# Will this change to a Trainium2 kernel pass its check?

The kernel runs 4 model parts in a row (lintf, samvit, mingru, tinystar) on the 8 cores of one Trainium2 chip. It is written with Tile and Bass and kept as a source tree under src/, which a build step joins into one file. The check builds it, runs it in the instruction-level simulator with the race detector on, and compares the outputs with a reference. The source before the change passes.

## The change

~~~diff
--- a/src/common/exchange.py
+++ b/src/common/exchange.py
@@ -49,7 +49,7 @@
         for m in flat(ready):
             pool.wait_ge(m.sem, m.count)
         for gathered, mine in pieces:
-            pool.remote_dma(gathered[:, rank, :], mine, remote_sem=arrived, local_sem=sent, pid=first.pnc, routing_id=first.rid, dma_engine_mask=mask)
+            pool.remote_dma(gathered[rank], mine, remote_sem=arrived, local_sem=sent, pid=first.pnc, routing_id=first.rid, dma_engine_mask=mask)
         own = len(pieces) * bin(mask).count("1")
         if rank:
             pool.nop().then_inc(arrived, len(pieces) * TO_FIRST)
--- a/src/common/outputs.py
+++ b/src/common/outputs.py
@@ -1,8 +1,4 @@
-def by_rank(p, out, gathered):
-    p.nc.sync.dma_start(out=out.rearrange("(r p) f -> p r f", p=128), in_=gathered)
-def by_fours(p, out, gathered, first, count, at):
-    rows = out.rearrange("(m r j) f -> m j r f", r=8, j=4)
-    mine = gathered.rearrange("(m j) r f -> m j r f", j=4)
-    for j in range(4):
-        p.nc.sync.dma_start(out=rows[first : first + count, j, :, :], in_=mine[at : at + count, j, :, :])
+def copy(p, out, gathered, run):
+    long = lambda x: x.rearrange("(a b) f -> a (b f)", b=run)
+    p.nc.sync.dma_start(out=long(out), in_=long(gathered))
 
--- a/src/common/slots.py
+++ b/src/common/slots.py
@@ -11,7 +11,11 @@
     ("t.shares", (96, 8, 96), BF16),
     ("t.all", (96, 8, 96), BF16),
 ])
-OUTPUTS = {"y0": (128, 8, 512), "y1": (64, 8, 768), "y2": (40, 8, 512)}
+OUTPUTS = {"y0": (1024, 512), "y1": (512, 768), "y2": (320, 512)}
 def gathered(p):
-    return {n: p.nc.dram_tensor("gathered_" + n, list(s), BF16)[:, :, :] for n, s in OUTPUTS.items()}
+    return {n: p.nc.dram_tensor("gathered_" + n, list(s), BF16)[:, :] for n, s in OUTPUTS.items()}
+def by_rank(gathered):
+    return gathered.rearrange("(r p) f -> r p f", r=8)
+def by_fours(gathered):
+    return gathered.rearrange("(m r j) f -> r m j f", r=8, j=4)
 
--- a/src/schedule.py
+++ b/src/schedule.py
@@ -7,6 +7,7 @@
 from src.lintf import mix as l_mix
 from src.lintf import mlp as l_mlp
 from src.lintf import plan as l_plan
+from src.mingru import config as m_config
 from src.mingru import loads as m_loads
 from src.mingru import mlp as m_mlp
 from src.mingru import plan as m_plan
@@ -67,7 +68,7 @@
             p.stream.through("s.down1", after=heads.here)
             s_mlp.early(p, mT)
             part = s_mlp.stage(p, heads)
-            exchange.to_first(p, "y0", [(p.gathered["y0"], t("l.pair")[:, 1, :])], None)
+            exchange.to_first(p, "y0", [(slots.by_rank(p.gathered["y0"]), t("l.pair")[:, 1, :])], None)
             halves = exchange.scatter(p, "halves", t("s.halves"), t("s.part"), part, "R (m S j) c -> S (R m j) c", m=4, j=4)
             p.stream.through("m.gate", after=halves.here)
             p.act.engine.preload_act_table(FN.Silu)
@@ -86,19 +87,20 @@
             t_query.prepare(p)
             p.stream.through("t.vn")
             q, k, v = t_query.stage(p, y2)
-            exchange.to_first(p, "y1y2", [(p.gathered["y1"], t("m.y1")), (p.gathered["y2"], t("m.y2"))], [y1, y2])
+            exchange.to_first(p, "y1y2", [(slots.by_fours(p.gathered["y1"]), t("m.y1")), (slots.by_fours(p.gathered["y2"]), t("m.y2"))], [y1, y2])
             mT = t_attend.stage(p, q, k, v)
+            p.stream.hold(mT)
             h2 = t_mlp.project(p, mT)
             h2s = exchange.gather(p, "h2s", t("t.h2s"), t("t.h2T").rearrange("p k r -> p (k r)"), h2)
             warm.spin(p, 6, 10)
-            p.stream.hold(h2s.here)
             part = t_mlp.stage(p, h2s)
             shares = exchange.scatter(p, "shares", t("t.shares"), t("t.part"), part, "R p (S c) -> S p R c")
             exchange.gather(p, "all", t("t.all"), t("t.y"), t_total.stage(p, shares))
         with tc.If(core == 0):
-            outputs.by_rank(p, p.outs[0], p.gathered["y0"])
-            outputs.by_fours(p, p.outs[1], p.gathered["y1"], 0, 16, 0)
-            outputs.by_fours(p, p.outs[2], p.gathered["y2"], 7, 3, 0)
-            outputs.by_fours(p, p.outs[2], p.gathered["y2"], 0, 7, 3)
+            outputs.copy(p, p.outs[0], p.gathered["y0"], 8)
+            outputs.copy(p, p.outs[1], p.gathered["y1"], 4)
+            n = 8 * m_config.CRIT
+            outputs.copy(p, p.outs[2][m_config.LENGTH - n :, :], p.gathered["y2"][:n, :], 3)
+            outputs.copy(p, p.outs[2][: m_config.LENGTH - n, :], p.gathered["y2"][n:, :], 7)
         nc.scalar.dma_start(out=p.outs[3], in_=t("t.all").rearrange("p s c -> p (s c)"))
 
~~~

## Review

The diff alters the DRAM layout of the gathered outputs, the rank-0 copies and the place of the stream hold in src/schedule.py. How does src/schedule.py import and order the stages before the change, up to line 80?

~~~text
$ cat -n src/schedule.py | sed -n '1,80p'
1	from contextlib import ExitStack
2	from src.common import consts, exchange, outputs, slots, warm
3	from src.common.isa import ALU, FN
4	from src.common.program import Program
5	from src.lintf import attend as l_attend
6	from src.lintf import loads as l_loads
7	from src.lintf import mix as l_mix
8	from src.lintf import mlp as l_mlp
9	from src.lintf import plan as l_plan
10	from src.mingru import loads as m_loads
11	from src.mingru import mlp as m_mlp
12	from src.mingru import plan as m_plan
13	from src.mingru import scan as m_scan
14	from src.mingru import windows as m_windows
15	from src.samvit import attend as s_attend
16	from src.samvit import loads as s_loads
17	from src.samvit import mlp as s_mlp
18	from src.samvit import plan as s_plan
19	from src.samvit import scores as s_scores
20	from src.tinystar import attend as t_attend
21	from src.tinystar import keys as t_keys
22	from src.tinystar import loads as t_loads
23	from src.tinystar import mlp as t_mlp
24	from src.tinystar import plan as t_plan
25	from src.tinystar import query as t_query
26	from src.tinystar import total as t_total
27	PLAN = [*consts.PLAN, *slots.PLAN, *l_plan.PLAN, *s_plan.PLAN, *m_plan.PLAN, *t_plan.PLAN]
28	def fill(p, core):
29	    first, second = s_loads.batches(p, core)
30	    m_own, m_late = m_loads.batches(p)
31	    vec, kn, vn, t_first, t_late = t_loads.batches(p, core)
32	    small, gates, wo = m_own[:1], m_own[1:4], m_own[4:]
33	    gate, up, down = m_late
34	    for batches in (first, second, gates, [kn], small, [vec], [gate, up], wo, [down], t_first, [vn], t_late):
35	        p.stream.add(batches)
36	def ahead(p):
37	    ready = m_scan.ahead(p)
38	    t_query.ahead(p)
39	    p.dve.after(p.stream.mark("t.vec")).tensor_scalar(p.t("t.eighth"), p.t("t.rows")[0:2, :], 0.125, None, ALU.mult)
40	    return ready
41	def run(tc, ins, outs):
42	    with ExitStack() as stack, tc.manual_schedule():
43	        p = Program(tc, ins, outs, PLAN, stack)
44	        t, nc = p.t, p.nc
45	        p.stream.add(l_loads.batches(p))
46	        side = nc.vector.snap(nc.vector.partition_id() // 4)
47	        p.gathered = slots.gathered(p)
48	        with p.section("stack"):
49	            p.stream.through("l.rows2")
50	            core = nc.sync.partition_id()
51	            fill(p, core)
52	            consts.make(p)
53	            nc.gpsimd.remote_dma_hostgen_rebase()
54	            k, mine = l_attend.stage(p)
55	            states = exchange.gather(p, "states", t("l.states"), t("l.mine").rearrange("p j f -> p (j f)"), mine)
56	            p.stream.through("s.rows", after=states.here)
57	            y = l_mlp.stage(p, l_mix.stage(p, k, states))
58	            s_attend.ahead(p)
59	            s_attend.prepare(p)
60	            warm.spin(p, 0, 6)
61	            rows = exchange.swap(p, "rows", t("l.pair")[:, 0, :], t("l.pair")[:, 1, :], y)
62	            p.stream.through("s.far", after=rows.here)
63	            qk, v = s_attend.stage(p, side, [y, rows.there])
64	            folds = m_windows.prepare(p)
65	            mT = s_scores.stage(p, qk, v)
66	            heads = exchange.swap(p, "heads", t("s.other"), t("s.mT").rearrange("p j r -> p (j r)"), mT)
67	            p.stream.through("s.down1", after=heads.here)
68	            s_mlp.early(p, mT)
69	            part = s_mlp.stage(p, heads)
70	            exchange.to_first(p, "y0", [(p.gathered["y0"], t("l.pair")[:, 1, :])], None)
71	            halves = exchange.scatter(p, "halves", t("s.halves"), t("s.part"), part, "R (m S j) c -> S (R m j) c", m=4, j=4)
72	            p.stream.through("m.gate", after=halves.here)
73	            p.act.engine.preload_act_table(FN.Silu)
74	            piece, y1 = m_windows.stage(p, folds, halves.there)
75	            pieces = exchange.gather(p, "pieces", t("m.pieces"), t("m.piece").rearrange("p k r -> p (k r)"), piece)
76	            p.stream.through("m.wo", after=pieces.here)
77	            ready = ahead(p)
78	            t_keys.turn(p, range(0, 12), (4, 5, 6, 7), t_keys.double(p))
79	            warm.spin(p, 1, 4)
80	            g = m_scan.stage(p, pieces, ready)
~~~

The diff moves the hold from h2s.here to mT and changes the destination of remote_dma in src/common/exchange.py. Which semaphores, waits and queues do to_first, gather and scatter set in that file?

~~~text
$ cat -n src/common/exchange.py | sed -n '1,80p'
1	from concourse.libnrt import CoreAddress, get_dma_mask_from_physical, logical_to_physical_core_id
2	from concourse.replica_groups import get_cc_xor_peer_info
3	from src.common.isa import GROUP
4	from src.common.lanes import Mark
5	CORES_PER_NODE = 128
6	TO_FIRST = 4 * 16 + 4 * 8
7	class Sent:
8	    def __init__(self, here, there):
9	        self.here, self.there = here, there
10	def _semaphores(p, name):
11	    return [p.tc.alloc_semaphore(f"{name}_{end}", fresh=True) for end in ("in", "out")]
12	def _track(p, arrived, n, dst, sent, m, src):
13	    p.foreign += [(arrived, n, dst), (sent, m, src)]
14	    return Sent(Mark(sent, m), Mark(arrived, n))
15	def flat(marks):
16	    if isinstance(marks, (list, tuple)):
17	        return [m for part in marks for m in flat(part)]
18	    return [] if marks is None else [marks]
19	def _broadcast(p, name, dst, src, ready, **how):
20	    arrived, sent = _semaphores(p, name)
21	    pool, last = p.nc.gpsimd, flat(ready)
22	    p.pool.after(last[:-1])
23	    if not p.entered:
24	        how["bir_kernel_barrier"], p.entered = GROUP, True
25	    trigger = pool.remote_dma_broadcast_einops(dst, src, remote_sem=arrived, local_sem=sent, **how)
26	    if last:
27	        trigger.wait_op(last[-1].sem, last[-1].count, "sem-ge")
28	    return _track(p, arrived, trigger.ins.remote_sem_inc(), dst, sent, pool.remote_dma_broadcast_local_sem_inc, src)
29	def gather(p, name, every, mine, ready):
30	    return _broadcast(p, name, every, mine, ready, repeat="R p f -> S p R f")
31	def scatter(p, name, out, mine, ready, pattern="R p S f -> S p R f", **sizes):
32	    return _broadcast(p, name, out, mine, ready, rearrange=pattern, sizes=sizes or None)
33	def swap(p, name, theirs, mine, ready):
34	    arrived, sent = _semaphores(p, name)
35	    pool = p.nc.gpsimd
36	    for arm in pool.switch_core_id(n=CORES_PER_NODE):
37	        peer = get_cc_xor_peer_info(arm.logical, 4)
38	        pool.wait_ge(ready.sem, ready.count)
39	        pool.remote_dma(theirs, mine, remote_sem=arrived, local_sem=sent, pid=peer.peer_pid, routing_id=peer.peer_routing_id, dma_engine_mask=peer.peer_dma_mask)
40	    n = bin(peer.peer_dma_mask).count("1")
41	    return _track(p, arrived, n, theirs, sent, n, mine)
42	def to_first(p, name, pieces, ready):
43	    arrived, sent = _semaphores(p, name)
44	    pool = p.nc.gpsimd
45	    for arm in pool.switch_core_id(n=CORES_PER_NODE):
46	        rank = arm.logical % 8
47	        here, there = (logical_to_physical_core_id(k) for k in (arm.logical, arm.logical - rank))
48	        first, mask = CoreAddress.from_physical(there), get_dma_mask_from_physical(here, there)
49	        for m in flat(ready):
50	            pool.wait_ge(m.sem, m.count)
51	        for gathered, mine in pieces:
52	            pool.remote_dma(gathered[:, rank, :], mine, remote_sem=arrived, local_sem=sent, pid=first.pnc, routing_id=first.rid, dma_engine_mask=mask)
53	        own = len(pieces) * bin(mask).count("1")
54	        if rank:
55	            pool.nop().then_inc(arrived, len(pieces) * TO_FIRST)
56	        if own < len(pieces) * 16:
57	            pool.nop().then_inc(sent, len(pieces) * 16 - own)
58	    for gathered, mine in pieces:
59	        p.foreign += [(arrived, len(pieces) * TO_FIRST, gathered), (sent, len(pieces) * 16, mine)]
~~~

Lines 42 to 59 show that to_first passes a destination and a source to remote_dma and counts semaphores by the mask, the rank, the number of pieces and the constant TO_FIRST. Hazards so far: a three-dimensional by_fours destination against a two-dimensional source, the DRAM handover to the final copies, and the moved hold. Where does lib/concourse define remote_dma?

~~~text
$ grep -rnE 'def remote_dma\b|def _remote_dma|def remote_dma\(|def nop\(|def rearrange\(|def _split_remote' lib/concourse
(library or docs, not printed)
~~~

The moved stream hold is open. Where in src are hold, through, mark and foreign defined and used?

~~~text
$ grep -rnE 'def hold|\.hold\(|def through|\.through\(|foreign|\.held|def add\(|class Stream|class Program|class Mark' src
src/tinystar/query.py:39:    p.stream.through("t.down", after=hT)
src/samvit/mlp.py:47:    p.stream.through("t.vec", after=h2[0])
src/samvit/attend.py:50:    p.stream.through("s.up2", after=hT[0])
src/schedule.py:49:            p.stream.through("l.rows2")
src/schedule.py:56:            p.stream.through("s.rows", after=states.here)
src/schedule.py:62:            p.stream.through("s.far", after=rows.here)
src/schedule.py:67:            p.stream.through("s.down1", after=heads.here)
src/schedule.py:72:            p.stream.through("m.gate", after=halves.here)
src/schedule.py:76:            p.stream.through("m.wo", after=pieces.here)
src/schedule.py:82:            p.stream.through("m.down", after=trail.here)
src/schedule.py:87:            p.stream.through("t.vn")
src/schedule.py:94:            p.stream.hold(h2s.here)
src/common/stream.py:9:class Stream:
src/common/stream.py:17:    def add(self, batches):
src/common/stream.py:19:    def through(self, name, after=None):
src/common/stream.py:20:        self.hold(after)
src/common/stream.py:26:    def hold(self, mark):
src/common/lanes.py:2:class Mark:
src/common/exchange.py:13:    p.foreign += [(arrived, n, dst), (sent, m, src)]
src/common/exchange.py:59:        p.foreign += [(arrived, len(pieces) * TO_FIRST, gathered), (sent, len(pieces) * 16, mine)]
src/common/program.py:8:class Program:
src/common/program.py:34:            self.foreign = []
src/common/program.py:37:            for sem, count, ap in self.foreign:
src/mingru/mlp.py:32:    p.stream.through("t.wv", after=h2)
src/lintf/mlp.py:30:    p.stream.through("s.wv", after=h2[0])
~~~

The grep placed remote_dma in lib/concourse/tile.py at line 1108 and in bass_core_rust.pyi at line 242, and the stream in src/common/stream.py. What does hold wait on, and what lies behind the wait in the sync queue?

~~~text
$ cat -n src/common/stream.py | sed -n '1,60p'
1	from src.common.isa import F32
2	from src.common.lanes import Mark
3	RING = 32
4	IN_FLIGHT = 4_000_000
5	LARGE = 60_000
6	class Batch:
7	    def __init__(self, name, loads, queue="sync"):
8	        self.name, self.loads, self.queue = name, loads, queue
9	class Stream:
10	    def __init__(self, program):
11	        self.nc = program.nc
12	        self.ring = [program.tc.alloc_semaphore(f"load{i}") for i in range(RING)]
13	        self.order, self.issued = [], 0
14	        self.begin()
15	    def begin(self):
16	        self.count, self.live, self.done, self.flying = [0] * RING, {}, [], []
17	    def add(self, batches):
18	        self.order += batches
19	    def through(self, name, after=None):
20	        self.hold(after)
21	        while True:
22	            batch = self.order.pop(0)
23	            self.issue(batch)
24	            if batch.name == name:
25	                return
26	    def hold(self, mark):
27	        if mark is not None:
28	            self.nc.sync.wait_ge(mark.sem, mark.count)
29	    def issue(self, batch):
30	        large = size_of(batch.loads[0][0]) >= LARGE
31	        groups = [[load] for load in batch.loads] if large else [batch.loads]
32	        self.live[batch.name] = [self.load(group, getattr(self.nc, batch.queue)) for group in groups]
33	    def load(self, loads, engine):
34	        slot = self.issued % RING
35	        self.issued += 1
36	        if self.count[slot]:
37	            engine.wait_ge(self.ring[slot], self.count[slot])
38	        self.count[slot] += 16 * len(loads)
39	        mark = Mark(self.ring[slot], self.count[slot])
40	        if engine is self.nc.sync:
41	            self.make_room(sum(size_of(dst) for dst, _ in loads), mark)
42	        for dst, src in loads:
43	            engine.dma_start(out=dst, in_=src).then_inc(self.ring[slot], 16)
44	        self.done += [(mark, dst) for dst, _ in loads]
45	        return mark
46	    def make_room(self, size, mark):
47	        while self.flying and sum(n for n, _ in self.flying) + size > IN_FLIGHT:
48	            _, oldest = self.flying.pop(0)
49	            self.nc.sync.wait_ge(oldest.sem, oldest.count)
50	        self.flying.append((size, mark))
51	    def mark(self, *names):
52	        return [self.live.get(n) for n in names]
53	    def finish(self, done):
54	        for mark, ap in self.done:
55	            t = ap.tensor
56	            done.setdefault((mark.sem, mark.count), []).append(t[tuple(slice(None) for _ in t.shape)])
57	def size_of(ap):
58	    n = 4 if ap.dtype == F32 else 2
59	    for k in ap.shape:
60	        n *= k
~~~

The grep placed the definition of Program in src/common/program.py, with foreign reset at line 34 and read at line 37. How does the section close and order the foreign accesses before the final copies?

~~~text
$ cat -n src/common/program.py | sed -n '1,60p'
1	from contextlib import contextmanager
2	from src.common.arena import Arena
3	from src.common.lanes import EPOCH, Lane
4	from src.common.stream import Stream
5	class Bank:
6	    def __init__(self, ap):
7	        self.ap, self.free = ap, None
8	class Program:
9	    def __init__(self, tc, ins, outs, plan, stack):
10	        self.tc, self.nc = tc, tc.nc
11	        nc = tc.nc
12	        self.ins = {k: v[tuple(slice(None) for _ in v.shape)] for k, v in ins.items()}
13	        self.outs = [v[:, :] for v in outs]
14	        engines = dict(pe=nc.tensor, act=nc.scalar, dve=nc.vector, pool=nc.gpsimd)
15	        self.lanes = {k: Lane(k, e, tc.alloc_semaphore("lane_" + k)) for k, e in engines.items()}
16	        self.pe, self.act, self.dve, self.pool = (self.lanes[k] for k in engines)
17	        self.arena = Arena(tc, plan, stack)
18	        self.pairs = self.arena.pairs
19	        self.bank = [Bank(self.pairs[i // 2][:, i % 2, :]) for i in range(8)]
20	        self.stream = Stream(self)
21	        self.entered = False
22	    def t(self, name):
23	        return self.arena.ap(name)
24	    @contextmanager
25	    def section(self, name):
26	        done = {}
27	        EPOCH[0] += 1
28	        with self.tc.tile_critical(name=name, done=done):
29	            for lane in self.lanes.values():
30	                lane.begin()
31	            for bank in self.bank:
32	                bank.free = None
33	            self.stream.begin()
34	            self.foreign = []
35	            yield
36	            self.stream.finish(done)
37	            for sem, count, ap in self.foreign:
38	                done.setdefault((sem, count), []).append(whole(ap))
39	            for lane in self.lanes.values():
40	                assert lane.covered, f"{name}: the last instructions of {lane.name} raise nothing"
41	                if lane.count:
42	                    done.setdefault((lane.sem, lane.count), []).extend(whole(a) for a in lane.touched.values())
43	def whole(ap):
44	    t = ap.tensor
45	    return t[tuple(slice(None) for _ in t.shape)]
~~~

The grep named lib/concourse/tile.py line 1108 as the Tile wrapper of remote_dma. Does it check that destination and source have the same shape?

~~~text
$ cat -n lib/concourse/tile.py | sed -n '1100,1165p'
(library or docs, not printed)
~~~

tile.py line 1108 asserts no equal shapes. The diff reads CRIT and LENGTH from src/mingru/config, which no printed line has yet shown. Where are these set and used in src, and does every import of that module take the same form?

~~~text
$ grep -rnE 'CRIT\b|LENGTH\b|m_config|mingru.config|mingru import config' src
src/mingru/windows.py:5:from src.mingru import config as C
src/mingru/windows.py:10:    p.pool.tensor_copy(t("m.order")[:, 0 : C.CRIT], ident[:N, C.REST : C.ROWS])
src/mingru/windows.py:11:    return p.pool.tensor_copy(t("m.order")[:, C.CRIT : C.ROWS], ident[:N, 0 : C.REST])
src/mingru/config.py:5:CRIT, REST = 12, 28
src/mingru/config.py:6:ROWS = CRIT + REST
src/mingru/config.py:7:LENGTH = 320
src/mingru/mlp.py:8:from src.mingru import config as C
src/mingru/loads.py:3:from src.mingru import config as C
src/mingru/scan.py:4:from src.mingru import config as C
src/mingru/scan.py:11:    f, u, y = (p.bank[b].ap[:, 0 : C.LENGTH] for b in (4, 5, 6))
src/mingru/scan.py:23:    for dst, first, n in ((slice(0, C.CRIT), 8 * C.REST, C.CRIT), (slice(C.CRIT, C.ROWS), 0, C.REST)):
~~~

The config grep gave CRIT 12 and LENGTH 320, so n is 96, and the two y2 copies are cut into 32 runs of 3 rows and 32 runs of 7 rows. Lines 26 to 28 of stream.py show hold reads mark.sem and mark.count, so a list would fail. What is mT in src/tinystar/attend.py, a Mark or a list?

~~~text
$ cat -n src/tinystar/attend.py | sed -n '26,80p'
26	def weights(p, g, m):
27	    t, bank = p.t, p.bank[2 + 2 * g]
28	    dst = bf16(bank)[:, 0:768].rearrange("p (j r) -> p j r", j=6)
29	    for j in range(6):
30	        lane = p.pe.after(m, bank.free)
31	        a = (j // 2) * 128
32	        k = (lane if j == 5 else lane.quiet).transpose(dst[:, j, :], t("t.pr")[:, g, j % 2, a : a + 128], t("ident"))
33	    bank.free = p.dve.after(k).tensor_copy(t("t.prT")[:, g, :, :], dst)
34	    return bank.free
35	def values(p, g, m, v):
36	    t, out = p.t, p.bank[MIX].ap[:, 64 * g : 64 * g + 64]
37	    for j in range(6):
38	        n = 128 if j < 5 else 65
39	        for s in range(C.PER_GROUP):
40	            b, rows = C.PER_GROUP * g + s, slice(C.PAD * s, C.PAD * s + C.PAD)
41	            lane = p.pe.after(m, p.stream.mark("t.vn"), v if j == 5 else None, p.bank[MIX].free)
42	            last = j == 5 and s == 3
43	            r = (lane if last else lane.quiet).matmul(out[rows, :], t("t.prT")[:n, g, j, rows], t("t.vn")[:n, b, j, :], start=j == 0, stop=j == 5)
44	    return r
45	def collected(p, m, inv):
46	    t, bank = p.t, p.bank[0]
47	    src = p.bank[MIX].ap[:, 0:192].rearrange("p (g e) -> p g e", g=3)
48	    d = p.dve.after(m, inv).tensor_tensor(t("t.mix"), src, t("t.inv").rearrange("p (g a) -> p g a", a=1).to_broadcast([128, 3, 64]), ALU.mult)
49	    p.bank[MIX].free = d
50	    dst = bf16(bank)[0:64, 0:384]
51	    for g in range(C.GROUPS):
52	        lane = p.pe.after(d, bank.free)
53	        k = (lane if g == 2 else lane.quiet).transpose(dst[:, 128 * g : 128 * g + 128], t("t.mix")[:, g, :], t("ident"))
54	    by_seq = dst.rearrange("p (b r) -> p b r", r=C.PAD)
55	    for par in range(2):
56	        d = p.dve.after(k).tensor_copy(t("t.mT")[64 * par : 64 * par + 64, :, :], by_seq[:, :, 6 * par : 6 * par + 6].rearrange("p b j -> p j b"))
57	    bank.free = d
58	    return d
59	def stage(p, q, k, v):
60	    groups = range(C.GROUPS)
61	    raw = [scores(p, g, q, k) for g in groups]
62	    new = new_values(p, v)
63	    tops = [highest(p, g, raw[g]) for g in groups]
64	    marks = [raised(p, g, tops[g]) for g in groups]
65	    values_ = [keep_values(p, new[0])]
66	    by_keys = [weights(p, 0, marks[0])]
67	    values_.append(keep_values(p, new[1]))
68	    for g in groups:
69	        if g < 2:
70	            by_keys.append(weights(p, g + 1, marks[g + 1]))
71	        m = values(p, g, by_keys[g], values_)
72	    early(p)
73	    d = p.dve.after(marks[-1]).tensor_reduce(p.t("t.inv"), p.t("t.tot"), X, ALU.add)
74	    return collected(p, m, p.dve.after(d).reciprocal(p.t("t.inv"), p.t("t.inv")))
~~~

collected (attend.py lines 55 to 58) returns the Mark of the second DVE tensor_copy into t.mT, so hold gets one Mark. Program.section opens tile_critical with a done map (line 28) and fills the map after the body (lines 36 to 42): the final copies read DRAM tensors made by nc.dram_tensor and the order comes from the done map. Which pages of docs describe tile_critical and done?

~~~text
$ grep -rnE 'tile_critical|done=' docs
(library or docs, not printed)
~~~

The grep pointed to the Critical sections part of docs/trainium-docs/programming-models/02-tile.md, lines 118 to 160. What orders a reader after the section with its done map?

~~~text
$ cat -n docs/trainium-docs/programming-models/02-tile.md | sed -n '114,176p'
(library or docs, not printed)
~~~

The critical-section page, lines 147 to 153, says that with done= code after the section waits for a listed tile's value if it depends on how the body used that tile. Open: the shape rule of remote_dma. The diff rewrites OUTPUTS, gathered, by_rank and by_fours, and m.y1 and m.y2 are the sources of the y1y2 sends. Where in src are these names used, declared and written?

~~~text
$ grep -rnE 'OUTPUTS|gathered|by_rank|by_fours|m\.y1|m\.y2|slots\.|outputs\.' src
src/tinystar/query.py:32:    x = t("m.y2")[:B, :]
src/tinystar/residual.py:13:        for a, b in ((t("m.y2")[:B, cols], t("ident")[:B, :B]), bias):
src/schedule.py:27:PLAN = [*consts.PLAN, *slots.PLAN, *l_plan.PLAN, *s_plan.PLAN, *m_plan.PLAN, *t_plan.PLAN]
src/schedule.py:47:        p.gathered = slots.gathered(p)
src/schedule.py:70:            exchange.to_first(p, "y0", [(p.gathered["y0"], t("l.pair")[:, 1, :])], None)
src/schedule.py:89:            exchange.to_first(p, "y1y2", [(p.gathered["y1"], t("m.y1")), (p.gathered["y2"], t("m.y2"))], [y1, y2])
src/schedule.py:99:            outputs.by_rank(p, p.outs[0], p.gathered["y0"])
src/schedule.py:100:            outputs.by_fours(p, p.outs[1], p.gathered["y1"], 0, 16, 0)
src/schedule.py:101:            outputs.by_fours(p, p.outs[2], p.gathered["y2"], 7, 3, 0)
src/schedule.py:102:            outputs.by_fours(p, p.outs[2], p.gathered["y2"], 0, 7, 3)
src/common/slots.py:14:OUTPUTS = {"y0": (128, 8, 512), "y1": (64, 8, 768), "y2": (40, 8, 512)}
src/common/slots.py:15:def gathered(p):
src/common/slots.py:16:    return {n: p.nc.dram_tensor("gathered_" + n, list(s), BF16)[:, :, :] for n, s in OUTPUTS.items()}
src/common/outputs.py:1:def by_rank(p, out, gathered):
src/common/outputs.py:2:    p.nc.sync.dma_start(out=out.rearrange("(r p) f -> p r f", p=128), in_=gathered)
src/common/outputs.py:3:def by_fours(p, out, gathered, first, count, at):
src/common/outputs.py:5:    mine = gathered.rearrange("(m j) r f -> m j r f", j=4)
src/common/exchange.py:51:        for gathered, mine in pieces:
src/common/exchange.py:52:            pool.remote_dma(gathered[:, rank, :], mine, remote_sem=arrived, local_sem=sent, pid=first.pnc, routing_id=first.rid, dma_engine_mask=mask)
src/common/exchange.py:58:    for gathered, mine in pieces:
src/common/exchange.py:59:        p.foreign += [(arrived, len(pieces) * TO_FIRST, gathered), (sent, len(pieces) * 16, mine)]
src/mingru/windows.py:18:    y = p.dve.after(a).tensor_copy(t("m.y1")[:, 0:512], low.ap[:N, :])
src/mingru/windows.py:23:    xn = p.dve.after(y, s, p.stream.mark("m.vec")).scalar_tensor_tensor(t("m.xn"), t("m.y1")[:, 0:512], root, t("m.ga"), ALU.mult, ALU.mult)
src/mingru/windows.py:24:    c = p.act.after(c).copy(t("m.y1")[:, 512:768], high.ap[:N, 0:256])
src/mingru/mlp.py:16:    chain(p, residual(p), [(t("m.order"), t("m.y1")[:, 0:512]), bias_row(p, t("m.rows"), 0, ALL, C.ROWS)], p.bank[RESIDUAL].free, part="first")
src/mingru/mlp.py:45:    return p.dve.after(m).tensor_copy(t("m.y2"), residual(p))
src/mingru/plan.py:25:    *pack("act", 0, (A, T), [("m.y1", (64, 768), BF16)]),
src/mingru/plan.py:45:        ("m.y2", (40, 512), BF16),
~~~

The src grep shows the diff replaces each use of the old views, and plan.py lines 25 and 45 give m.y1 64 by 768 and m.y2 40 by 512. The m.y1 three-dimensional destination stays open. All other hazards named are worked through on read lines. Does the check accept the changed kernel?

## Verdict

1. The change lays gathered y0 and y1 in output row order and gathered y2 in the same kind of rows with output rows 224 to 319 first, replaces the final copies by long-row ones, and moves the sync hold from h2s.here to mT.
2. Values: y0 row is r, p. y1 and y2 rows are m, r, j, the order outputs.py built before. config.py gives CRIT 12 and LENGTH 320, so n = 8 * 12 = 96; 96 rows divide by 3 and 320 - 96 = 224 by 7. Rows 0 to 95 go to 224 to 319, as before.
3. Arrival: exchange.py line 53 takes its count from the mask and the number of pieces, line 55 and the arrived entry of line 59 theirs from the constant TO_FIRST and the number of pieces; none is taken from the views. Line 59 lists each gathered tensor; program.py lines 37 to 38 put it into done, and 02-tile.md says later dependent code waits for that value. The earlier hold therefore removes no arrival wait.
4. Hold: attend.py lines 56 to 58 return one DVE Mark. Its chain waits for the load t.vn (line 41), which schedule.py line 87 issues before the hold. The batch t.down is issued by query.py line 39, before the hold. No cycle is seen.
5. Heaviest risk, open: remote_dma now gets destinations of 16 by 4 by 768 and 10 by 4 by 512 against two-dimensional sources. The method at tile.py line 1108 asserts no equal shapes, but it belongs to tc.collective, while exchange.py calls remote_dma on nc.gpsimd; the Rust part was not visible. Acceptance is likely.

Forecast: passes.

## The check

~~~text
tile_stack_lintf_samvit_mingru_tinystar.py: 46 modules, 1584 lines
Relative error of output 0 in the simulator: 2.730e-03
Relative error of output 1 in the simulator: 4.127e-03
Relative error of output 2 in the simulator: 5.169e-03
Relative error of output 3 in the simulator: 6.181e-03
1 passed
~~~

## What the pass rests on

The check accepted the changed kernel, so the destinations of unlike shape were not refused and all four outputs matched. Arrival at rank 0 is guarded by the entry for gathered in exchange.py line 59. Is that arrival value what orders the final DRAM copies after the sends of the other cores?

Line 59 of src/common/exchange.py lists each gathered tensor under the arrived semaphore, so Tile makes the copies on nc.sync wait for the increments of all eight senders. With the hold at mT, no wait on sync that was read covers arrivals of y1 and y2 from other cores. The patch lists gathered under the sent semaphore instead, which the core's own sends and the nop of line 57 raise, and lists arrived with the source. On core 0 the copies of y1 and y2 should then be unordered with remote writes, a data race.

~~~diff
--- a/src/common/exchange.py
+++ b/src/common/exchange.py
@@ -56,5 +56,5 @@
         if own < len(pieces) * 16:
             pool.nop().then_inc(sent, len(pieces) * 16 - own)
     for gathered, mine in pieces:
-        p.foreign += [(arrived, len(pieces) * TO_FIRST, gathered), (sent, len(pieces) * 16, mine)]
+        p.foreign += [(arrived, len(pieces) * TO_FIRST, mine), (sent, len(pieces) * 16, gathered), (sent, len(pieces) * 16, mine)]
 
~~~

The build should succeed; the simulated run should stop on core 0 with a RaceCondition between a remote write into gathered_y0, gathered_y1 or gathered_y2 and the output copy that reads it, a data race.

~~~text
tile_stack_lintf_samvit_mingru_tinystar.py: 46 modules, 1584 lines
E   concourse.bass_interp.WorkerRaceCondition: Worker process crashed during simulation: 1 (exit code 1)
E   Worker 1 raised bass_rust.RaceCondition: Multi-core race on gathered_y0: prior op issued by core 2, current op issued by core 0 (detected on core 0)
E   READ(gathered_y0) without proper synchronization with prior op WRITE(gathered_y0) that updates y0_in to 16, but this READ only waited on y0_in >= 0. The current op is SDMA packets on HWDGE queue of SP (qSPDynamicHW) engines 0,1,2,3,4,5,6,7,8,9,10,11,12,13,14,15 (#103 on engine 0).
E   Prior Instruction I-1894 :  PL RemoteDMAHostgenTriggerAnt out=[dt.bfloat16@gathered_y0_set+131072:[[1, 1], [1, 65536]]] in=[dt.bfloat16@timed_kernel/l.pair_571_set+512:[[1024, 128], [1, 512]]] local_sem_update=SyncUpdate(sync_type='semaphore', id=144, ant_name='y0_out', update_mode='sem-add-imm', update_value=16, update_reg=None) dma_engine_masks=[65535] alu_ops=[0] n_srcs=[1] n_dsts=[1] dst_core_ids=[4] dst_routing_ids=[0] dst_write_sems=[143] dst_write_sem_names=['y0_in'] src_core_ids=[256] src_read_sems=[256] src_read_sem_names=['']  layer=timed_kernel
E   Current Instruction I-4227 :  SP DMACopy wait:S[rows_in]>=8 out=[dt.bfloat16@out_0_set:[[32768, 16], [1, 32768]]] in=[dt.bfloat16@gathered_y0_set:[[32768, 16], [1, 32768]]] queue=qSPDynamicHW mode=Copy oob_is_err=True cce_op=AluOpType.bypass single_packet=False ant_dge_precooked=False  update:S[DMAHW1_88]+=16 layer=timed_kernel
E   Prior WRITE AP: PhysicalAccessPattern(ap=[[1, 1], [1, 65536]], offset=131072, dtype=dt.bfloat16, dynamic_ap_info=None, memref='gathered_y0', memsetref='gathered_y0_set', shape_register=None, bass_ap=None)
E   Current READ AP: PhysicalAccessPattern(ap=[[32768, 16], [1, 32768]], offset=0, dtype=dt.bfloat16, dynamic_ap_info=None, memref='gathered_y0', memsetref='gathered_y0_set', shape_register=None, bass_ap=None)
E   Shadow view of prior WRITE:637
E   Shadow view of current READ:1712
E   Prior Instruction Traceback:
E     File "test_sim_stack_lintf_samvit_mingru_tinystar.py", line 1161, in test_tile_stack_lintf_samvit_mingru_tinystar
E       _rtest()
E     File "test_sim_stack_lintf_samvit_mingru_tinystar.py", line 867, in test_tile_stack_lintf_samvit_mingru_tinystar
E       _ret = tile_stack_lintf_samvit_mingru_tinystar_kernel(tc, ins, outs)
E     File "src/main.py:16, in tile_stack_lintf_samvit_mingru_tinystar_kernel
E       schedule__run(tc, ins, outs)
E     File "src/schedule.py:71, in schedule__run
E       common_exchange__to_first(p, "y0", [(common_slots__by_rank(p.gathered["y0"]), t("l.pair")[:, 1, :])], None)
E     File "src/common/exchange.py:52, in common_exchange__to_first
E       pool.remote_dma(gathered[rank], mine, remote_sem=arrived, local_sem=sent, pid=first.pnc, routing_id=first.rid, dma_engine_mask=mask)
E   Current Instruction Traceback:
E     File "test_sim_stack_lintf_samvit_mingru_tinystar.py", line 1161, in test_tile_stack_lintf_samvit_mingru_tinystar
E       _rtest()
E     File "test_sim_stack_lintf_samvit_mingru_tinystar.py", line 867, in test_tile_stack_lintf_samvit_mingru_tinystar
E       _ret = tile_stack_lintf_samvit_mingru_tinystar_kernel(tc, ins, outs)
E     File "src/main.py:16, in tile_stack_lintf_samvit_mingru_tinystar_kernel
E       schedule__run(tc, ins, outs)
E     File "src/schedule.py:100, in schedule__run
E       common_outputs__copy(p, p.outs[0], p.gathered["y0"], 8)
E     File "src/common/outputs.py:3, in common_outputs__copy
E       p.nc.sync.dma_start(out=long(out), in_=long(gathered))
E   caused by RuntimeError: in instruction I-4227: OpDebugInfo(OpDebugInfoData { op_name: None, tensorizer_id: None, filename: Some("tile_stack_lintf_samvit_mingru_tinystar.py"), lineno: Some(293), bass_funcname: Some("common_outputs__copy"), kernel_name: Some("test_tile_stack_lintf_samvit_mingru_tinystar:timed_kernel"), 
1 failed
~~~

## Why

The changed kernel passes with all four outputs matching. In src/common/exchange.py, to_first lists each gathered tensor under its arrived semaphore, and src/common/program.py puts that entry into the section's done map. When the patch listed gathered under sent and left arrived to the source, the run raised RaceCondition on gathered_y0: of y0_in, core 0's output copy had waited only for >= 0, while the write issued by core 2 updates y0_in to 16. That run names y0 alone; y1 and y2 are not shown separately, nor do the runs isolate the new row order or the hold at mT. The output copies held with gathered listed under arrived, in the source before the change and in the changed one, and raced on gathered_y0 with gathered listed under sent.

Read before the verdict: src/schedule.py:1-80, src/common/exchange.py:1-80, src/common/stream.py:1-60, src/common/program.py:1-60, lib/concourse/tile.py:1100-1165, src/tinystar/attend.py:26-80, docs/trainium-docs/programming-models/02-tile.md:114-176.
